# Will this change to a Trainium2 kernel pass its check?

The kernel runs 3 model parts in a row (olmo, olmoed, whisper) on the 8 cores of one Trainium2 chip. It is written with Tile and Bass and kept as a source tree under src/, which a build step joins into one file. The check builds it, runs it in the instruction-level simulator with the race detector on, and compares the outputs with a reference. The source before the change passes.

## The change

~~~diff
--- a/src/olmo/buffers.py
+++ b/src/olmo/buffers.py
@@ -7,7 +7,7 @@
 g_m2 512 all.first join
 g_m2_rows 512 join olmoed.experts
 xT0 4096 qkv join
-xT1 4096 qkv mlp
+xT1 4096 qkv join1
 rope_same 4096 qkv qkv1
 rope_other 4096 qkv qkv1
 qk_stat0 32 qkv qkv
@@ -17,40 +17,40 @@
 turned10 512 qkv qkv
 turned01 512 qkv1 attend1
 turned11 512 qkv1 attend1
-v0 512 qkv1 proj1
-v1 512 attend proj1
+v0 512 qkv1 join
+v1 512 attend join
 qT0 512 qkv attend
 kT0 512 qkv attend1
 qT1 512 attend attend1
 kT1 512 attend attend1
-sm_s 1024 attend proj1 2
-sm_e 512 attend proj1 2
-sm_p 512 attend proj1 2
-sm_top 32 attend proj1 2
-sm_bias 32 attend proj1 2
-sm_total 32 attend proj1 2
-sm_inv 32 attend proj1 2
+sm_s 1024 attend join 2
+sm_e 512 attend join 2
+sm_p 512 attend join 2
+sm_top 32 attend join 2
+sm_bias 32 attend join 2
+sm_total 32 attend join 2
+sm_inv 32 attend join 2
 qk_scale0 32 attend attend
 qk_scale1 32 attend1 attend1
 pT0 512 attend attend
-pT1 1024 attend1 proj1
+pT1 1024 attend1 join
 mix0 512 attend proj
-mix1 512 attend1 join
-y_sq0 512 proj proj1
+mix1 512 attend1 proj1
+y_sq0 512 proj join
 y_own0 512 proj join
 y_sum0 32 proj join
-y_sq1 512 proj1 join
-y_own1 512 proj1 mlp
-y_sum1 32 proj1 mlp
-scaled 1024 join mlp
-x1T0 1024 join join1 4
-x1T1 1024 mlp olmoed.attend 4
-hid0 2048 mlp finish
-hid1 2048 mlp olmoed.attend
-part0 1024 mlp finish 4
+y_sq1 512 proj1 join1
+y_own1 512 proj1 join1
+y_sum1 32 proj1 join1
+scaled 1024 join join1
+x1T0 1024 join proj1 4
+x1T1 1024 join1 olmoed.attend 4
+hid0 2048 mlp join1
+hid1 2048 join1 olmoed.attend
+part0 1024 proj1 finish 4
 part1 1024 finish olmoed.experts 4
-x1_own0 512 mlp finish
-x1_own1 512 mlp olmoed.finish
+x1_own0 512 proj1 finish
+x1_own1 512 join1 olmoed.experts
 z_part 32 finish olmoed.finish 2
 z_base 32 finish olmoed.finish 2
 z_root 32 finish olmoed.finish 2
--- a/src/schedule.py
+++ b/src/schedule.py
@@ -81,27 +81,30 @@
         k.stream.run(1, after=k.exchange.arrival["mixes0"])
     with k.stage("olmo", "attend1"):
         mix(k, c1, exps, v)
-    with k.stage("olmo", "proj1"):
-        join.send_output(k, c1, project_out(k, c1, w["o"]), small["olmo"]["g_a2"])
-        k.stream.forget("olmo_o")
     with k.stage("olmo", "join"):
         k.warm(1500)
         gain = k.sb("g_m2_rows", [P, 256], BF)
         spread_rows(k, gain[:], small["olmo"]["g_m2"][:])
         m0 = mlp.Mlp(k, c0, join.join(k, c0, xT[0]))
-        k.stream.run(14, after=k.exchange.arrival["y_sums0"])
+        k.stream.run(13, after=k.exchange.arrival["y_sums0"])
     with k.stage("olmo", "mlp"):
         rows = [m0.first_block(0)]
-        m1 = mlp.Mlp(k, c1, join.join(k, c1, xT[1]))
-        k.filler.add("mlp1", m1.steps())
-        own = [own_rows(k, f"x1_own{m.ch.tb}", m.x1T) for m in (m0, m1)]
+    with k.stage("olmo", "proj1"):
+        join.send_output(k, c1, project_out(k, c1, w["o"]), small["olmo"]["g_a2"])
+        k.stream.forget("olmo_o")
+        k.stream.run(1)
+    with k.stage("olmo", "mlp"):
         rows.append(m0.first_block(1))
+        own = [own_rows(k, "x1_own0", m0.x1T)]
         for i in range(2):
             m0.flip(i, rows[i])
         with k.stage("olmoed", "enter"):
             small["olmoed"]["g_a_rows"] = k.sb("g_a_rows", [P, 256], BF)
             spread_rows(k, small["olmoed"]["g_a_rows"][:], small["olmoed"]["g_a"][:])
         m0.first_down()
+        m1 = mlp.Mlp(k, c1, join.join(k, c1, xT[1]))
+        own.append(own_rows(k, "x1_own1", m1.x1T))
+        k.filler.add("mlp1", m1.steps())
     with k.stage("olmo", "finish"):
         k.fill(11000)
         x2 = finish.finish(k, c0, own[0], gain)
--- a/src/stages.py
+++ b/src/stages.py
@@ -1,6 +1,6 @@
 STAGES = [
     "all.first",
-    *(f"olmo.{s}" for s in ("enter", "qkv", "qkv1", "attend", "attend1", "proj", "proj1", "join", "mlp", "join1", "finish")),
+    *(f"olmo.{s}" for s in ("enter", "qkv", "qkv1", "attend", "attend1", "proj", "join", "mlp", "proj1", "join1", "finish")),
     *(f"olmoed.{s}" for s in ("enter", "qkv", "attend", "proj", "join", "experts", "sums", "finish")),
     *(f"whisper.{s}" for s in ("enter", "selfattn", "selfout", "cross", "crossout", "mlp", "down")),
     "all.last",
~~~

## Review

The diff moves proj1 behind join and the first mlp block in src/schedule.py, lowers one k.stream.run count from 14 to 13 and adds a k.stream.run(1). This reads the lines around that hunk: which stream.run, forget and filler calls stand before and after the moved stage, and does the stage join1 named in the diff occur there?

~~~text
$ cat -n src/schedule.py | sed -n '43,122p'
43	    c0, c1 = Chain(OLMO, 0), Chain(OLMO, 1)
44	    k.stream.run(7)
45	    small_loads(k, small, vec)
46	    k.sp_pid()
47	    w = {n: cut(k.stream.get(f"olmo_{n}"), 16, 256) for n in "qkv"}
48	    with k.stage("olmo", "qkv"):
49	        k.warm(3000)
50	        xT = [enter.flip_prompt(k, small["olmo"]["x"][0], 0)]
51	        tables = make_tables(k, OLMO, small["olmo"]["gain"], small["olmo"]["turn"])
52	        h0 = lambda kt: xT[0][:, kt]
53	        h1 = lambda kt: xT[1][:, kt]
54	        stat = [k.sb(f"qk_stat{tb}", [P, 2]) for tb in range(2)]
55	        rows = k.sb("k_rows", [P, 2 * P])
56	        k.warm(2000)
57	        tq = qkv.turned(k, c0, 0, qkv.project(k, h0, w["q"]), stat[0], tables)
58	        k.warm(1500)
59	        tk = qkv.turned(k, c0, 1, qkv.project(k, h0, w["k"]), stat[0], tables)
60	        qkv.send_stat(k, c0, stat[0])
61	        xT.append(enter.flip_prompt(k, small["olmo"]["x"][1], 1))
62	        q1 = qkv.project(k, h1, w["q"])
63	        qT, kT = zip(flip_both(k, c0, tq, tk))
64	        k1 = qkv.project(k, h1, w["k"])
65	    with k.stage("olmo", "qkv1"):
66	        tq, tk = qkv.turned(k, c1, 0, q1, stat[1], tables), qkv.turned(k, c1, 1, k1, stat[1], tables)
67	        qkv.send_stat(k, c1, stat[1])
68	        v = [values(k, c0, h0, w["v"])]
69	        k.warm(1500)
70	    with k.stage("olmo", "attend"):
71	        mix(k, c0, exponentials(k, c0, qT[0], kT, rows), v)
72	        w["o"] = cut(k.stream.get("olmo_o"), 16, 256)
73	    with k.stage("olmo", "attend1"):
74	        q1T, k1T = flip_both(k, c1, tq, tk)
75	        v.append(values(k, c1, h1, w["v"]))
76	        exps = exponentials(k, c1, q1T, [kT[0], k1T], rows)
77	        k.stream.forget("olmo_q", "olmo_k", "olmo_v")
78	    with k.stage("olmo", "proj"):
79	        k.warm(1000)
80	        join.send_output(k, c0, project_out(k, c0, w["o"]), small["olmo"]["g_a2"])
81	        k.stream.run(1, after=k.exchange.arrival["mixes0"])
82	    with k.stage("olmo", "attend1"):
83	        mix(k, c1, exps, v)
84	    with k.stage("olmo", "proj1"):
85	        join.send_output(k, c1, project_out(k, c1, w["o"]), small["olmo"]["g_a2"])
86	        k.stream.forget("olmo_o")
87	    with k.stage("olmo", "join"):
88	        k.warm(1500)
89	        gain = k.sb("g_m2_rows", [P, 256], BF)
90	        spread_rows(k, gain[:], small["olmo"]["g_m2"][:])
91	        m0 = mlp.Mlp(k, c0, join.join(k, c0, xT[0]))
92	        k.stream.run(14, after=k.exchange.arrival["y_sums0"])
93	    with k.stage("olmo", "mlp"):
94	        rows = [m0.first_block(0)]
95	        m1 = mlp.Mlp(k, c1, join.join(k, c1, xT[1]))
96	        k.filler.add("mlp1", m1.steps())
97	        own = [own_rows(k, f"x1_own{m.ch.tb}", m.x1T) for m in (m0, m1)]
98	        rows.append(m0.first_block(1))
99	        for i in range(2):
100	            m0.flip(i, rows[i])
101	        with k.stage("olmoed", "enter"):
102	            small["olmoed"]["g_a_rows"] = k.sb("g_a_rows", [P, 256], BF)
103	            spread_rows(k, small["olmoed"]["g_a_rows"][:], small["olmoed"]["g_a"][:])
104	        m0.first_down()
105	    with k.stage("olmo", "finish"):
106	        k.fill(11000)
107	        x2 = finish.finish(k, c0, own[0], gain)
108	        k.stream.run(3, after=k.exchange.arrival["parts0"])
109	        return x2, m1, lambda: second_block(k, c1, own[1], gain)
110	def second_block(k, ch, own, gain):
111	    with k.stage("olmo", "finish1"):
112	        x2 = finish.finish(k, ch, own, gain)
113	        k.exchange.gather("y0_rows1", x2[:], ROWS, j=8, i=16)
114	def olmoed(k, small, vec, x2, m1, second, add_memory):
115	    c = Chain(OLMOED, 0)
116	    with k.stage("olmoed", "enter"):
117	        e_enter.send_input(k, OLMOED, x2, small["g_a_rows"])
118	        tables = make_tables(k, OLMOED, small["gain"], small["turn"])
119	        k.fill(7500)
120	        hT = e_enter.receive_input(k)
121	        h = lambda kt: hT[:, kt]
122	        k.stream.run(2, after=k.exchange.arrival["hT"])
~~~

Lines 84-92 show forget("olmo_o") standing before run(14) in the old order; with the change run(13) comes before forget and run(1) after it. The stage join1 is not in lines 43-122. This follows stream.run and forget: where is the stream class defined, and which stream calls does all of src/ hold?

~~~text
$ grep -rnE 'stream\b|def (forget|run|get|slot|first_block|first_down|steps)\b|join1|proj1' src
src/olmoed/experts.py:10:        slots = {w: [k.stream.get(f"olmoed_{w}{e}{h}") for h in range(2)] for w in ("gate", "up")}
src/olmoed/experts.py:14:        k.stream.forget(*(f"olmoed_{w}{e}{h}" for w in ("gate", "up") for h in range(2)))
src/olmoed/experts.py:15:        k.stream.run(LOADS[e])
src/olmoed/experts.py:22:    k.pipeline.partial_sums(parts, hid, [k.stream.get(n) for n in names], 16, lambda n, part: send_piece(k, "parts", part, n))
src/olmoed/experts.py:23:    k.stream.forget(*names)
src/olmoed/plan.py:12:        k.stream.add(f"olmoed_{n}", shard(k.ins[f"olmoed_w_{n}"][:, :]))
src/olmoed/plan.py:13:    k.stream.add("olmoed_o", by_head(k.ins["olmoed_w_o"][:, :]))
src/olmoed/plan.py:18:                k.stream.add(f"olmoed_{w}{e}{h}", rows(k.ins[f"olmoed_w_{w}"][e], 4 * h, 4, 512))
src/olmoed/plan.py:22:            k.stream.add(f"olmoed_down{e}{h}", tall(k.ins["olmoed_w_down"][e], 2 * h, 2))
src/stages.py:3:    *(f"olmo.{s}" for s in ("enter", "qkv", "qkv1", "attend", "attend1", "proj", "proj1", "join", "mlp", "join1", "finish")),
src/whisper/mlp.py:8:    w = [cut(k.stream.get("wh_up0"), 6, 640), cut(k.stream.get("wh_up1"), 4, 640)]
src/whisper/mlp.py:26:    k.stream.forget("wh_up0", "wh_up1")
src/whisper/mlp.py:30:    w = [cut(k.stream.get(f"wh_down{i}"), 20, 160) for i in range(2)]
src/whisper/mlp.py:37:    k.stream.forget("wh_down0", "wh_down1")
src/whisper/plan.py:19:        k.stream.add("wh_ckv", lambda: head_loads(k, 0, "w_ck") + head_loads(k, 1, "w_cv"))
src/whisper/plan.py:22:        k.stream.add(f"wh_mem{i}", [((lambda s, f=f: cut(s, 3, 1280)[:, f]), mem[:, f]) for f in range(3)])
src/whisper/plan.py:24:    add = k.stream.add
src/whisper/memory.py:8:    def steps(self, k, cfg, vec):
src/whisper/memory.py:13:            mem = cut(k.stream.get(f"wh_mem{ch}"), 3, 1280)
src/whisper/memory.py:14:            w = [head_cols(k.stream.get("wh_ckv"), i) for i in range(2)]
src/whisper/memory.py:21:            k.stream.forget(f"wh_mem{ch}")
src/whisper/memory.py:38:        k.stream.forget("wh_ckv")
src/schedule.py:44:    k.stream.run(7)
src/schedule.py:47:    w = {n: cut(k.stream.get(f"olmo_{n}"), 16, 256) for n in "qkv"}
src/schedule.py:72:        w["o"] = cut(k.stream.get("olmo_o"), 16, 256)
src/schedule.py:77:        k.stream.forget("olmo_q", "olmo_k", "olmo_v")
src/schedule.py:81:        k.stream.run(1, after=k.exchange.arrival["mixes0"])
src/schedule.py:84:    with k.stage("olmo", "proj1"):
src/schedule.py:86:        k.stream.forget("olmo_o")
src/schedule.py:92:        k.stream.run(14, after=k.exchange.arrival["y_sums0"])
src/schedule.py:108:        k.stream.run(3, after=k.exchange.arrival["parts0"])
src/schedule.py:122:        k.stream.run(2, after=k.exchange.arrival["hT"])
src/schedule.py:123:    w = {n: cut(k.stream.get(f"olmoed_{n}"), 16, 256) for n in "qkvo"}
src/schedule.py:135:        k.stream.forget("olmoed_q", "olmoed_k", "olmoed_v")
src/schedule.py:136:        k.stream.run(2, after=k.exchange.arrival["qk_stats"])
src/schedule.py:140:        k.stream.forget("olmoed_o")
src/schedule.py:141:        k.stream.run(1, after=k.exchange.arrival["mixes"])
src/schedule.py:145:        k.stream.run(8, after=k.exchange.arrival["y_sums"])
src/schedule.py:153:        k.stream.run(4)
src/schedule.py:160:        k.stream.run(2, after=k.exchange.arrival["parts"])
(77 lines in all)
~~~

The printed part shows stream.run calls in src/schedule.py and src/olmoed/experts.py and adds in src/olmoed/plan.py and src/whisper/plan.py, but it stops at 40 of 77 lines and does not show the stream class. This continues from those names: where are run, forget, add and get defined, and in which lines is a stream or ring constructed?

~~~text
$ grep -rnE 'def (forget|run|get|add|stage|fill|first_block|first_down|steps|sb|join|own_rows|send_output|project_out|gather|partial_sums)\(|[sS]tream\(|stream import|plan import|\.plan\(' src
src/olmoed/join.py:12:def join(k, ch, gain):
src/whisper/memory.py:4:from src.whisper.plan import head_cols
src/whisper/memory.py:8:    def steps(self, k, cfg, vec):
src/whisper/heads.py:22:def project_out(k, name, w_out, bias):
src/schedule.py:201:def plan_stream(k, small):
src/schedule.py:202:    olmo_plan.plan(k, OLMO, small["olmo"])
src/schedule.py:208:def run(tc, ins, outs):
src/schedule.py:222:            plan_stream(k, small)
src/common/proj.py:3:def project_out(k, ch, w):
src/common/owners.py:9:def own_rows(k, tag, xT):
src/common/filler.py:5:    def add(self, name, steps):
src/common/filler.py:8:    def fill(self, ns):
src/common/gated.py:24:def partial_sums(k, parts, hid, w, kts):
src/common/stream.py:12:    def add(self, name, parts):
src/common/stream.py:16:    def run(self, slots, after=None):
src/common/stream.py:37:    def get(self, name):
src/common/stream.py:39:    def forget(self, *names):
src/common/exchange.py:13:    def gather(self, name, src, pattern, at=None, **sizes):
src/common/pipeline.py:33:    def partial_sums(self, parts, hid, slots, kts, send):
src/common/kernel.py:8:from src.common.stream import Stream
src/common/kernel.py:16:        self.stream = Stream(self, stack)
src/common/kernel.py:31:    def stage(self, layer, name):
src/common/kernel.py:36:    def sb(self, tag, shape, dtype=F32):
src/common/kernel.py:42:    def fill(self, ns):
src/olmo/mlp.py:18:    def first_block(self, i):
src/olmo/mlp.py:20:    def first_down(self):
src/olmo/mlp.py:38:    def steps(self):
src/olmo/join.py:4:def send_output(k, ch, y, gain):
src/olmo/join.py:12:def join(k, ch, xT):
~~~

The last lines put run, add, get and forget at src/common/stream.py lines 12 to 39, built from src/common/kernel.py line 16. This reads the class: what does a run count consume, how is a slot placed in SBUF, and what must have been forgotten before a slot is loaded again?

~~~text
$ cat -n src/common/stream.py | sed -n '1,50p'
1	from src.common.order import wait_for
2	from src.common.types import BF, P
3	SLOTS = 18
4	SLOT = 4096
5	RUN = 2048
6	class Stream:
7	    def __init__(self, k, stack):
8	        self.k = k
9	        self.pool = stack.enter_context(k.tc.sbuf_pool(name="ring", bufs=SLOTS))
10	        self.landed = [k.tc.alloc_semaphore(f"landed{i}") for i in range(SLOTS)]
11	        self.items, self.slots, self.next, self.turn, self.gate = [], {}, 0, 0, None
12	    def add(self, name, parts):
13	        self.items.append((name, parts))
14	    def small(self, load):
15	        self.items.append((None, load))
16	    def run(self, slots, after=None):
17	        self.gate = after or self.gate
18	        while self.next < len(self.items) and (slots or self.items[self.next][0] is None):
19	            name, what = self.items[self.next]
20	            self.next += 1
21	            if name is None:
22	                what()
23	            else:
24	                self._load(name, what)
25	                slots -= 1
26	    def _load(self, name, parts):
27	        parts = parts() if callable(parts) else parts
28	        slot, sem = self.pool.tile([P, SLOT], BF, tag="slot", name=f"w_{name}"), self.landed[self.turn % SLOTS]
29	        self.turn += 1
30	        with self.k.tc.tile_critical(name=f"load_{name}", done={(sem, 16 * len(parts)): [slot]}) as section:
31	            for view, src in parts:
32	                self.k.nc.sync.dma_start(out=view(slot), in_=src, max_dma_last_dim=RUN).then_inc(sem, 16)
33	        if self.gate is not None:
34	            wait_for(self.k.tc, section, self.gate, "keeps the DMA engines free for an exchange")
35	            self.gate = None
36	        self.slots[name] = slot
37	    def get(self, name):
38	        return self.slots[name]
39	    def forget(self, *names):
40	        for name in names:
41	            del self.slots[name]
~~~

The earlier grep named src/olmoed/plan.py lines 12 to 22 as holders of stream.add for the second layer, while src/schedule.py line 202 calls olmo_plan.plan first. This reads the second layer's plan: in which order are the parts added, and how many slots does each take?

~~~text
$ cat -n src/olmoed/plan.py | sed -n '1,30p'
1	from src.common.rope import load_tables
2	from src.common.slots import by_head, rows, shard, tall
3	from src.common.types import P
4	def load_vectors(k, cfg, small):
5	    ins, queue = k.ins, k.nc.sync
6	    load_tables(k, cfg, small["gain"], small["turn"], queue)
7	    queue.dma_start(out=small["g_a"][:], in_=ins["olmoed_g_a"][:].rearrange("(j c) -> j c", j=8))
8	    queue.dma_start(out=small["g_m"][:].rearrange("p (r b) -> p r b", b=2), in_=ins["olmoed_g_m"][:].rearrange("(r p b) -> p r b", p=P, b=2))
9	    queue.dma_start(out=small["gates_bf"][:], in_=ins["olmoed_gates"][:, :])
10	def plan_attention(k):
11	    for n in ("q", "k", "v"):
12	        k.stream.add(f"olmoed_{n}", shard(k.ins[f"olmoed_w_{n}"][:, :]))
13	    k.stream.add("olmoed_o", by_head(k.ins["olmoed_w_o"][:, :]))
14	def plan_products(k, experts):
15	    for e in experts:
16	        for w in ("gate", "up"):
17	            for h in range(2):
18	                k.stream.add(f"olmoed_{w}{e}{h}", rows(k.ins[f"olmoed_w_{w}"][e], 4 * h, 4, 512))
19	def plan_sums(k, experts):
20	    for e in experts:
21	        for h in range(2):
22	            k.stream.add(f"olmoed_down{e}{h}", tall(k.ins["olmoed_w_down"][e], 2 * h, 2))
~~~

The call olmo_plan.plan at src/schedule.py line 202 points to the plan of the first layer, whose file name is likely src/olmo/plan.py after the pattern of src/olmoed/plan.py. This reads it: which names stand seventh, eighth and later in the stream, that is, what do run(7), run(1), run(13) and run(1) load?

~~~text
$ cat -n src/olmo/plan.py | sed -n '1,40p'
1	from src.common.rope import load_tables
2	from src.common.slots import by_head, columns, shard, tall
3	from src.common.types import P
4	def plan(k, cfg, small):
5	    nc, ins, add = k.nc, k.ins, k.stream.add
6	    def prompt(tb, queue):
7	        queue.dma_start(out=small["x"][tb][:], in_=ins["olmo_x"][tb * P : (tb + 1) * P, :])
8	    prompt(0, nc.scalar)
9	    load_tables(k, cfg, small["gain"], small["turn"], nc.scalar)
10	    nc.scalar.dma_start(out=small["g_a2"][:], in_=ins["olmo_g_a2"][:].rearrange("(p b) -> p b", b=2))
11	    nc.scalar.dma_start(out=small["g_m2"][:], in_=ins["olmo_g_m2"][:].rearrange("(j c) -> j c", j=8))
12	    add("olmo_q", shard(ins["olmo_w_q"][:, :]))
13	    add("olmo_k", shard(ins["olmo_w_k"][:, :]))
14	    k.stream.small(lambda: prompt(1, nc.sync))
15	    add("olmo_v", shard(ins["olmo_w_v"][:, :]))
16	    add("olmo_o", by_head(ins["olmo_w_o"][:, :]))
17	    for i in range(2):
18	        for w in ("gate", "up"):
19	            for h in range(2):
20	                add(f"olmo_{w}{i}{h}", columns(ins[f"olmo_w_{w}"][:, 512 * i : 512 * i + 512], 4 * h, 4))
21	    for i in range(4):
22	        add(f"olmo_down{i}", tall(ins["olmo_w_down"][:, :], 2 * i, 2))
~~~

With src/common/stream.py line 9 giving 18 slots and src/olmo/plan.py lines 12-22 giving 16 names in order, the nineteenth to twenty-first loads reuse the slots of olmo_q, olmo_k and olmo_v and the twenty-second that of olmo_o. Open now: slot reuse, sync queue order, and shared bytes from the new lifetimes. This reads src/common/kernel.py, named by the grep: how do sb and stage use the stage ranges?

~~~text
$ cat -n src/common/kernel.py | sed -n '1,65p'
1	from contextlib import ExitStack, contextmanager
2	from src.common.arena import Arena
3	from src.common.banks import Banks
4	from src.common.consts import Consts
5	from src.common.exchange import Exchange
6	from src.common.filler import Filler
7	from src.common.pipeline import Pipeline
8	from src.common.stream import Stream
9	from src.common.types import F32, P
10	WARM = 263
11	class Kernel:
12	    def __init__(self, tc, ins, outs, plans, stack: ExitStack):
13	        self.tc, self.nc, self.ins, self.outs = tc, tc.nc, ins, outs
14	        self.layer, self.pids = "all", {}
15	        self.arena, self.bank_plan = Arena(tc, stack, plans), Banks(tc, stack)
16	        self.stream = Stream(self, stack)
17	        self.exchange = Exchange(self, stack)
18	        self.pipeline = Pipeline(self)
19	        self.filler = Filler()
20	    def make_consts(self):
21	        self.consts = Consts(self)
22	    def sp_pid(self):
23	        if "sp" not in self.pids:
24	            self.pids["sp"] = self.nc.sync.partition_id()
25	        return self.pids["sp"]
26	    def dve_pid(self):
27	        if "dve" not in self.pids:
28	            self.pids["dve"] = self.nc.vector.partition_id()
29	        return self.pids["dve"]
30	    @contextmanager
31	    def stage(self, layer, name):
32	        before, self.layer = self.layer, layer
33	        with self.nc.named_scope(f"{layer}.{name}"):
34	            yield
35	        self.layer = before
36	    def sb(self, tag, shape, dtype=F32):
37	        return self.arena.tile(self.layer, tag, list(shape), dtype)
38	    def ps(self, tag, shape, dtype=F32):
39	        return self.bank_plan.tile(tag, shape, dtype)
40	    def dram(self, name, shape, dtype):
41	        return self.nc.dram_tensor(name, list(shape), dtype)
42	    def fill(self, ns):
43	        self.warm(self.filler.fill(ns))
44	    def warm(self, ns):
45	        if ns < WARM:
46	            return
47	        scratch = self.ps("spare", [P, 512])
48	        for _ in range(int(ns // WARM)):
49	            self.nc.tensor.matmul(scratch[:], self.consts.ident_bf[:], self.consts.pick[:, 0:4].rearrange("p j x i -> p (j x i)"), start=True, stop=True)
~~~

Line 37 of src/common/kernel.py hands every tag to Arena.tile with the layer and not the stage, so the stage in the code does not pick the range. This reads src/common/arena.py, imported at line 2: how does a range such as x1T0 join to proj1 become an offset, may two tags share bytes, and what orders the later tag behind the earlier one?

~~~text
$ cat -n src/common/arena.py | sed -n '1,70p'
1	from src.common.types import BF
2	from src.stages import STAGES
3	GRAIN = 32
4	def up(n):
5	    return (n + GRAIN - 1) // GRAIN * GRAIN
6	class Buffer:
7	    def __init__(self, layer, tag, size, first, last, copies):
8	        self.key, self.size, self.copies = (layer, tag), up(size), copies
9	        self.first, self.last, self.at = STAGES.index(first), STAGES.index(last), None
10	        assert self.first <= self.last, self.key
11	    def meets(self, other):
12	        return self.first <= other.last and other.first <= self.last
13	def read_plan(layer, text):
14	    for line in text.strip().split("\n"):
15	        tag, size, first, last, *more = line.split()
16	        first, last = (s if "." in s else f"{layer}.{s}" for s in (first, last))
17	        yield Buffer(layer, tag, int(size), first, last, int(more[0]) if more else 1)
18	def place(buffers):
19	    placed = []
20	    for b in sorted(buffers, key=lambda b: (-b.size * b.copies, b.first)):
21	        b.at = 0
22	        for other in sorted((o for o in placed if b.meets(o)), key=lambda o: o.at):
23	            if b.at + b.size * b.copies <= other.at:
24	                break
25	            b.at = max(b.at, other.at + other.size * other.copies)
26	        placed.append(b)
27	    return max(b.at + b.size * b.copies for b in placed)
28	class Arena:
29	    def __init__(self, tc, stack, plans):
30	        buffers = [b for layer, text in plans.items() for b in read_plan(layer, text)]
31	        self.size = place(buffers)
32	        self.plan = {b.key: b for b in buffers}
33	        assert len(self.plan) == len(buffers), "a tag is planned twice"
34	        self.pool = stack.enter_context(tc.sbuf_pool(name="arena", bufs=1))
35	        self.count = 0
36	    def tile(self, layer, tag, shape, dtype):
37	        b = self.plan.get((layer, tag)) or self.plan[("all", tag)]
38	        size = 2 if dtype == BF else 4
39	        for n in shape[1:]:
40	            size *= n
41	        assert size <= b.size, f"{b.key}: {size} > {b.size}"
42	        self.count += 1
43	        pad = [128, b.size // (2 if dtype == BF else 4)]
44	        whole = self.pool.tile(pad, dtype, tag=f"{b.key[0]}_{tag}", offset=b.at, bufs=b.copies, name=f"{b.key[0]}_{tag}_{self.count}")
45	        flat = whole[0 : shape[0], 0 : size // (2 if dtype == BF else 4)]
46	        if len(shape) == 2:
47	            return flat
48	        names = "abcdef"[: len(shape) - 1]
49	        return flat.rearrange(f"p ({' '.join(names)}) -> p {' '.join(names)}", **{n: s for n, s in zip(names[:-1], shape[1:-1])})
~~~

src/common/arena.py lines 11-12 and 18-27 let two tags share bytes when their planned stages do not meet, so for a pair that place puts on the same bytes the order in code of the last reads of one and the first write of the other is to be looked at. This reads src/olmo/mlp.py, named by the grep: which tags do first_block, flip, first_down and steps touch, and what do they take from the stream?

~~~text
$ cat -n src/olmo/mlp.py | sed -n '1,60p'
1	from src.common.gated import flip_hidden, gated, partial_sums, send_piece
2	from src.common.slots import cut
3	from src.common.types import BF, P
4	class Mlp:
5	    def __init__(self, k, ch, x1T):
6	        self.k, self.ch, self.x1T = k, ch, x1T
7	        with k.stage("olmo", "mlp"):
8	            self.hid = k.sb(f"hid{ch.tb}", [P, 8, P], BF)
9	    def slots(self, which, i):
10	        return [self.k.stream.get(f"olmo_{which}{i}{h}") for h in range(2)]
11	    def new_parts(self):
12	        with self.k.stage("olmo", "down"):
13	            return [self.k.sb(f"part{self.ch.tb}", [P, 512], BF) for _ in range(4)]
14	    def flip(self, i, rows):
15	        flip_hidden(self.k, self.hid[:, 4 * i : 4 * i + 4], rows)
16	    def send(self, n, part):
17	        send_piece(self.k, f"parts{self.ch.tb}", part, n)
18	    def first_block(self, i):
19	        return self.k.pipeline.gated(self.x1T, self.slots("gate", i), self.slots("up", i), 0.5)
20	    def first_down(self):
21	        self.k.pipeline.partial_sums(self.new_parts(), self.hid, [self.k.stream.get(f"olmo_down{u}") for u in range(4)], 8, self.send)
22	    def block(self, i):
23	        k = self.k
24	        def weight(which):
25	            w = [cut(s, 8, 512) for s in self.slots(which, i)]
26	            return lambda kt: w[kt // 8][:, kt % 8]
27	        rows = yield from gated(k, lambda kt: self.x1T[kt // 4][:, kt % 4], weight("gate"), weight("up"), 0.5)
28	        k.stream.forget(*(f"olmo_{w}{i}{h}" for w in ("gate", "up") for h in range(2)))
29	        yield 300
30	        self.flip(i, rows)
31	        yield 300
32	    def down(self):
33	        k = self.k
34	        self.parts = self.new_parts()
35	        w = [cut(k.stream.get(f"olmo_down{u}"), 2, 2048) for u in range(4)]
36	        yield from partial_sums(k, self.parts, self.hid, lambda kt: w[kt // 2][:, kt % 2], 8)
37	        k.stream.forget(*(f"olmo_down{u}" for u in range(4)))
38	    def steps(self):
39	        for part in (self.block(0), self.block(1), self.down()):
40	            yield from part
41	    def send_all(self):
42	        for n, part in enumerate(self.parts):
43	            self.send(n, part)
~~~

src/olmo/mlp.py shows hid0 written in flip and read in first_down, and rows from first_block(0) held until flip, now across proj1; the tag behind those rows was not shown. Tags listed to proj1 or earlier may end before that. This reads src/olmo/buffers.py from the diff: which tags end at mlp or begin at proj1, above all those of the gated rows?

~~~text
$ cat -n src/olmo/buffers.py | sed -n '1,80p'
1	BUFFERS = """
2	x_nat0 4096 all.first qkv
3	x_nat1 4096 all.first qkv
4	rope_gain 1024 all.first qkv
5	rope_turn 512 all.first qkv
6	g_a2 32 all.first proj1
7	g_m2 512 all.first join
8	g_m2_rows 512 join olmoed.experts
9	xT0 4096 qkv join
10	xT1 4096 qkv mlp
11	rope_same 4096 qkv qkv1
12	rope_other 4096 qkv qkv1
13	qk_stat0 32 qkv qkv
14	qk_stat1 32 qkv qkv1
15	k_rows 1024 qkv attend1
16	turned00 512 qkv qkv
17	turned10 512 qkv qkv
18	turned01 512 qkv1 attend1
19	turned11 512 qkv1 attend1
20	v0 512 qkv1 proj1
21	v1 512 attend proj1
22	qT0 512 qkv attend
23	kT0 512 qkv attend1
24	qT1 512 attend attend1
25	kT1 512 attend attend1
26	sm_s 1024 attend proj1 2
27	sm_e 512 attend proj1 2
28	sm_p 512 attend proj1 2
29	sm_top 32 attend proj1 2
30	sm_bias 32 attend proj1 2
31	sm_total 32 attend proj1 2
32	sm_inv 32 attend proj1 2
33	qk_scale0 32 attend attend
34	qk_scale1 32 attend1 attend1
35	pT0 512 attend attend
36	pT1 1024 attend1 proj1
37	mix0 512 attend proj
38	mix1 512 attend1 join
39	y_sq0 512 proj proj1
40	y_own0 512 proj join
41	y_sum0 32 proj join
42	y_sq1 512 proj1 join
43	y_own1 512 proj1 mlp
44	y_sum1 32 proj1 mlp
45	scaled 1024 join mlp
46	x1T0 1024 join join1 4
47	x1T1 1024 mlp olmoed.attend 4
48	hid0 2048 mlp finish
49	hid1 2048 mlp olmoed.attend
50	part0 1024 mlp finish 4
51	part1 1024 finish olmoed.experts 4
52	x1_own0 512 mlp finish
53	x1_own1 512 mlp olmoed.finish
54	z_part 32 finish olmoed.finish 2
55	z_base 32 finish olmoed.finish 2
56	z_root 32 finish olmoed.finish 2
57	z_scaled 1024 finish olmoed.finish
58	x2_own0 512 finish olmoed.experts
59	x2_own1 512 olmoed.experts whisper.enter
60	"""
~~~

Lines 1-60 show no tag for gated rows, so their plan lies elsewhere; x1_own1 changes its end from olmoed.finish to olmoed.experts, while second_block reads it. From src/schedule.py line 109 and those plan lines: in which olmoed stage is second called?

~~~text
$ grep -rnE 'second\b|second_block|"olmoed", "|^[a-z_0-9]+ [0-9]+ (olmo|all)\.[a-z0-9]+ (olmo|all)|m1\.send_all|\.fill\(|k\.filler|plans = |_BUFFERS|sb\(f?"(gated|rows|g_|sq|hid|h_)' src
src/olmoed/experts.py:6:    gates, hid = k.sb("gates", [P, 4]), k.sb("hid", [P, 16, P], BF)
src/olmoed/enter.py:8:    h = k.sb("h_own", [P, 256], BF)
src/olmoed/enter.py:17:    hT = k.sb("h_flat", [P, 16, P], BF)
src/whisper/selfattn.py:26:    k.fill(1200)
src/whisper/enter.py:16:    h = k.sb("h_own", [P, 256], BF)
src/whisper/buffers.py:2:wh_head_bias 32 all.first all.last
src/whisper/buffers.py:3:wh_row_bias 960 all.first all.last
src/whisper/buffers.py:4:wh_ln 96 all.first all.last
src/whisper/buffers.py:6:wh_up_bias 32 all.first all.last
src/whisper/residual.py:21:    k.fill(1500)
src/schedule.py:89:        gain = k.sb("g_m2_rows", [P, 256], BF)
src/schedule.py:96:        k.filler.add("mlp1", m1.steps())
src/schedule.py:101:        with k.stage("olmoed", "enter"):
src/schedule.py:102:            small["olmoed"]["g_a_rows"] = k.sb("g_a_rows", [P, 256], BF)
src/schedule.py:106:        k.fill(11000)
src/schedule.py:109:        return x2, m1, lambda: second_block(k, c1, own[1], gain)
src/schedule.py:110:def second_block(k, ch, own, gain):
src/schedule.py:114:def olmoed(k, small, vec, x2, m1, second, add_memory):
src/schedule.py:116:    with k.stage("olmoed", "enter"):
src/schedule.py:119:        k.fill(7500)
src/schedule.py:124:    with k.stage("olmoed", "qkv"):
src/schedule.py:132:        k.fill(7000)
src/schedule.py:133:    with k.stage("olmoed", "attend"):
src/schedule.py:137:        k.filler.finish("mlp1")
src/schedule.py:138:    with k.stage("olmoed", "proj"):
src/schedule.py:142:        k.fill(6000)
src/schedule.py:143:    with k.stage("olmoed", "join"):
src/schedule.py:146:    with k.stage("olmoed", "experts"):
src/schedule.py:147:        m1.send_all()
src/schedule.py:151:        hid = experts.experts(k, OLMOED, h2T, small["gates_bf"], {2: second})
src/schedule.py:152:    with k.stage("olmoed", "sums"):
src/schedule.py:156:    with k.stage("olmoed", "finish"):
src/schedule.py:158:        k.fill(7000)
src/schedule.py:166:        k.fill(7500)
src/schedule.py:179:        k.fill(10500)
src/schedule.py:183:        k.fill(5000)
src/schedule.py:186:        k.filler.finish("memory")
src/schedule.py:190:        k.fill(3500)
src/schedule.py:193:        k.fill(3500)
src/schedule.py:197:        k.fill(5500)
(89 lines in all)
~~~

Lines 146-151 hand second to experts.experts inside stage experts, so x1_own1 ends where its reader stands. Still open: whether first_block(0)'s rows hold PSUM across proj1, who counts arrivals, and where fill is called. This continues from Pipeline, project_out, Exchange and Banks: which PSUM tags, arrival semaphores and fills do the lines of src/common name?

~~~text
$ grep -rnE '\.ps\(|alloc_sem|wait_ge|\.fill\(|arrival|bufs=|BANK|": \(?[0-9]|sb\(f?"(g|rows|act)|rows\.append|remote|self\.sems?\b' src/common
src/common/proj.py:5:    y = k.ps("mm", [P, 512])[:, 0:256].rearrange("p (b t) -> p b t", b=2)
src/common/proj.py:12:    sums, out = k.ps("small", [P, P]), k.sb(f"y_sum{ch.sfx}", [P, 1])
src/common/owners.py:5:    z = k.ps("mm", [P, 512])[:, 0:256]
src/common/owners.py:17:    tr = k.ps("tr", [P, 8, P], BF)
src/common/owners.py:24:    tr, out = k.ps("tr", [P, 8, P], BF), k.sb(tag, [P, 16, 16], BF)
src/common/owners.py:30:    n, acc = chunks.shape[0], k.ps("small", [P, 256])
src/common/filler.py:19:            self.fill(1)
src/common/arena.py:34:        self.pool = stack.enter_context(tc.sbuf_pool(name="arena", bufs=1))
src/common/arena.py:44:        whole = self.pool.tile(pad, dtype, tag=f"{b.key[0]}_{tag}", offset=b.at, bufs=b.copies, name=f"{b.key[0]}_{tag}_{self.count}")
src/common/banks.py:3:    "mm": (0, 1, 4),
src/common/banks.py:4:    "spare": (4, 1, 1),
src/common/banks.py:5:    "tr": (5, 1, 2),
src/common/banks.py:6:    "small": (7, 1, 1),
src/common/banks.py:8:BANK = 2048
src/common/banks.py:11:        self.pool = stack.enter_context(tc.psum_pool(name="banks", bufs=1))
src/common/banks.py:16:        n = banks * BANK // (4 if dtype == F32 else 2)
src/common/banks.py:17:        whole = self.pool.tile([128, n], dtype, tag=tag, offset=first * BANK, bufs=copies, name=f"{tag}_{self.count}")
src/common/gated.py:12:        acc.append(k.ps("mm", [P, 512]))
src/common/gated.py:20:    tr = k.ps("tr", [P, 8, P], BF)
src/common/gated.py:27:        y = k.ps("mm", [P, 512])
src/common/stream.py:9:        self.pool = stack.enter_context(k.tc.sbuf_pool(name="ring", bufs=SLOTS))
src/common/stream.py:10:        self.landed = [k.tc.alloc_semaphore(f"landed{i}") for i in range(SLOTS)]
src/common/consts.py:30:        self.group = sb("group", [P, 8, 16])
src/common/rope.py:10:    rows = k.ps("mm", [P, 512])
src/common/attention.py:4:    tr = k.ps("tr", [P, 8, P], BF)
src/common/attention.py:13:        s = k.ps("mm", [P, 512])[:, 0:n]
src/common/attention.py:35:        tr = k.ps("tr", [P, 8, P], BF)
src/common/attention.py:41:    acc, out = k.ps("mm", [P, 512]), k.sb(f"mix{ch.sfx}", [P, 2, P], BF)
src/common/boxes.py:3:    "mixes0": (0, 256), "parts0": (0, 256), "x2T": (0, 32), "wh_mixes1": (0, 192), "wh_out": (0, 160),
src/common/boxes.py:4:    "mixes1": (1, 256), "parts1": (1, 256), "wh_rows1": (1, 160), "wh_hids2": (1, 96),
src/common/boxes.py:5:    "ys0": (2, 256), "mixes": (2, 256), "wh_in": (2, 160), "wh_mixes2": (2, 192), "wh_hids1": (2, 192),
src/common/boxes.py:6:    "ys1": (3, 256), "x1s": (3, 256), "wh_rows2": (3, 160),
src/common/boxes.py:7:    "hT": (4, 256), "parts": (4, 256), "wh_hids0": (4, 192),
src/common/boxes.py:10:STATS = {"qk_stats0": 2, "qk_stats1": 2, "qk_stats": 2, "y_sums0": 1, "y_sums1": 1, "y_sums": 1, "wh_stats1": 6, "wh_stats2": 6}
src/common/exchange.py:8:        self.sems, self.due = dict(zip(self.inbox, self.cc.sems)), dict.fromkeys(self.inbox, 0)
src/common/exchange.py:9:        self.arrival = {}
src/common/exchange.py:12:        self.due[name] += self.cc.remote_dma_broadcast_einops(dst, src, remote_sem=self.sems[name], **word)
src/common/exchange.py:19:        self.arrival[name] = self.cc.wait_inc(self.sems[name], self.due.pop(name), acquire=[box])
src/common/qkv.py:8:    acc = k.ps("mm", [P, 512])
src/common/pipeline.py:7:        self.sets = [{n: k.tc.alloc_semaphore(f"pipe_{n}{i}") for n in ("gate", "up", "act", "mid", "out")} for i in range(2)]
(52 lines in all)
~~~

The lines answer in part: project_out, accumulators and own_rows draw mm, tr and small banks, of which mm has 4 copies, tr 2 and small 1; arrivals are keyed by name, and parts0 shares box 0 with mixes0. The fill lines were not shown for every file, and the bodies of src/common/pipeline.py and src/olmo/join.py stay unread. The question for the check is whether the later proj1 and the new stage order leave a hazard that these lines do not close.

## Verdict

1. The change puts proj1 after join(c0) and first_block(0), moves join(c1) behind first_down, splits run(14) into 13 and 1, and changes planned tile ranges, some to shorter (x1_own1) and some to longer ones (xT1, mix1).
2. Ring: src/common/stream.py has 18 slots and run(7) plus run(1) load eight. run(13) ends at load 21, on the slot of olmo_v, forgotten at line 77 of src/schedule.py. Load 22 reuses the slot of olmo_o; run(1) follows project_out of c1 and forget. The count stays 22 before run(3). This risk weighs most, and it closes.
3. Arena: overlap follows STAGES. x1T0 is last read by own_rows and first_block(1), before join(c1) opens x1T1 and Mlp opens hid1, which start at join1. hid0 is read in first_down, before finish. x1_own1 ends at experts, where line 151 hands over second.
4. Gated rows now live across proj1. Their tag was not printed; the steps of m1 likely use it until olmoed.attend, so its range likely spans proj1. This is open, and small.
5. Exchange: parts0 reuses box 0 of mixes0. Its sends follow join(c0), which needs y0 from peers that have read mixes0, likely safe. ys1 has box 3; x1s reuses it much later, likely after join(c1) on every core.
6. Pipeline semaphore sets: the order first_block(0), first_block(1), first_down is unchanged. The bodies stay unread, so this is open, with low weight.

Forecast: passes.

## The check

~~~text
tile_stack_olmo_olmoed_whisper.py: 51 modules, 1629 lines
Relative error of output 0 in the simulator: 5.200e-03
Relative error of output 1 in the simulator: 6.083e-03
Relative error of output 2 in the simulator: 7.068e-03
1 passed
~~~

## What the pass rests on

The changed kernel passed, with run(14) split into run(13) and run(1). With an unsplit run(14) in the place of run(13), load 22 would stand in the source ahead of the project_out of c1 that reads olmo_o. This follows the ring's pool.tile at src/common/stream.py line 28 into the library: when is a rotating slot released?

~~~text
$ grep -rnE 'release|waiting for tile slot|rotat|bufs' lib/concourse/tile.py
(library or docs, not printed)
~~~

Those lines of lib/concourse/tile.py speak, among other things, of buffers released to another core and of auto_bufs, and do not show when a ring slot is released; they name a file tile_pool_trace.rs. This asks the documentation pages: what do they say of a slot's release and of a tile that is used after a later tile took its slot?

~~~text
$ grep -rnE 'tile slot|slot.*releas|releas.*slot|released|deadlock.*(slot|bufs|tile)|bufs.*(deadlock|wait)' docs
(library or docs, not printed)
~~~

The documentation grep pointed to docs/trainium-docs/programming-models/02-tile.md lines 36 and 48, on released pools and tiles placed by offset, but those lines do not show the end of a ring slot. This reads around them: what may an offset tile that is reused too early do?

~~~text
$ cat -n docs/trainium-docs/programming-models/02-tile.md | sed -n '22,68p'
(library or docs, not printed)
~~~

Lines 48 and 62 of docs/trainium-docs/programming-models/02-tile.md bear on this: by line 48, for a tile placed with offset=, the first write is held back until every use of tiles written before on those bytes is over; by line 62, one instruction that has its input in one tile and its output in another on the same bytes is refused at the compile as a deadlock. The pair x1T0 and x1T1 in src/olmo/buffers.py no longer meets. From place in src/common/arena.py: which other planned tiles have 4096 bytes or more, or copies, and could push x1T1 off those bytes?

~~~text
$ grep -rnE '^[a-zA-Z_0-9]+ ([4-9][0-9]{3}|[0-9]{5,}) |^[a-zA-Z_0-9]+ (1024|2048|[0-9]{4}) [^ ]+ [^ ]+ [0-9]+$' src
src/olmoed/buffers.py:16:h_flat 4096 enter qkv
src/olmoed/buffers.py:37:h2T 1024 join experts 4
src/olmoed/buffers.py:39:hid 4096 experts sums
src/olmoed/buffers.py:40:part 1024 sums finish 4
src/whisper/buffers.py:9:wh_keys 9216 olmoed.finish cross
src/whisper/buffers.py:10:wh_values 4704 olmoed.finish cross
src/whisper/buffers.py:11:wh_memT 7680 olmoed.finish selfout
src/whisper/buffers.py:22:wh_hT 1920 enter down 2
src/whisper/buffers.py:44:wh_p 2304 cross cross 2
src/common/plan.py:27:hid_rows 1024 olmo.mlp olmoed.experts 2
src/common/plan.py:28:box0 4096 all.first all.last
src/common/plan.py:29:box1 4096 all.first all.last
src/common/plan.py:30:box2 4096 all.first all.last
src/common/plan.py:31:box3 4096 all.first all.last
src/common/plan.py:32:box4 4096 all.first all.last
src/olmo/buffers.py:2:x_nat0 4096 all.first qkv
src/olmo/buffers.py:3:x_nat1 4096 all.first qkv
src/olmo/buffers.py:9:xT0 4096 qkv join
src/olmo/buffers.py:10:xT1 4096 qkv join1
src/olmo/buffers.py:11:rope_same 4096 qkv qkv1
src/olmo/buffers.py:12:rope_other 4096 qkv qkv1
src/olmo/buffers.py:26:sm_s 1024 attend join 2
src/olmo/buffers.py:46:x1T0 1024 join proj1 4
src/olmo/buffers.py:47:x1T1 1024 join1 olmoed.attend 4
src/olmo/buffers.py:50:part0 1024 proj1 finish 4
src/olmo/buffers.py:51:part1 1024 finish olmoed.experts 4
~~~

By the printed sizes and place, x_nat0 and x_nat1 take 0 and 4096, xT0 8192, xT1 12288; x1T0 then takes 0, part0 4096 and x1T1 again 0, so x1T0 and x1T1 share bytes 0 to 4095. From the call own_rows in the hunk: which engine reads x1T in src/common/owners.py, so that a read of x1T1 ahead of first_block(1) would block?

~~~text
$ cat -n src/common/owners.py | sed -n '1,34p'
1	import concourse.bass as bass
2	from src.common.pe import accumulate
3	from src.common.types import BF, P
4	def summed(k, parts):
5	    z = k.ps("mm", [P, 512])[:, 0:256]
6	    pick = k.consts.pick[:].rearrange("p j x i -> p j (x i)")
7	    accumulate(k.nc, z, ((pick[:, j], parts[:, 256 * j : 256 * j + 256]) for j in range(8)))
8	    return z
9	def own_rows(k, tag, xT):
10	    nc = k.nc
11	    mine, rows = k.sb("own_cols", [P, 2, 8, 16], BF), k.sb(tag, [P, 256], BF)
12	    tiles = xT if isinstance(xT, list) else [xT]
13	    n = 8 // len(tiles)
14	    for q, x in enumerate(tiles):
15	        own = x[:, :, bass.ds(k.dve_pid() * 16, 16)]
16	        nc.vector.tensor_copy(mine[:, :, n * q : n * q + n], own.rearrange("p (j b) i -> p b j i", b=2))
17	    tr = k.ps("tr", [P, 8, P], BF)
18	    for b in range(2):
19	        nc.tensor.transpose(tr[:, b], mine[:, b].rearrange("p j i -> p (j i)"), k.consts.ident_bf[:])
20	    nc.scalar.copy(rows[:].rearrange("p (c b) -> p b c", b=2), tr[:, 0:2])
21	    return rows
22	def flipped(k, tag, rows):
23	    nc = k.nc
24	    tr, out = k.ps("tr", [P, 8, P], BF), k.sb(tag, [P, 16, 16], BF)
25	    for b in range(2):
26	        nc.tensor.transpose(tr[:, b], rows.rearrange("p (c b) -> p b c", b=2)[:, b], k.consts.ident_bf[:])
27	    nc.vector.tensor_copy(out[:].rearrange("p (j b) i -> p b j i", b=2), tr[:, 0:2].rearrange("p b (j i) -> p b j i", i=16))
28	    return out
29	def spread_rows(k, out, chunks):
30	    n, acc = chunks.shape[0], k.ps("small", [P, 256])
31	    k.nc.tensor.matmul(acc[:], k.consts.spread[0:n], chunks, start=True, stop=True)
32	    k.nc.scalar.copy(out, acc[:])
~~~

src/common/owners.py lines 11-20 show a vector copy from x1T into own_cols, then transposes on the tensor engine, so with own_rows of c1 ahead of first_block(1), the vector copies that read x1T1 and the transposes that read own_cols both come first in the source. With x1T0 and x1T1 on bytes 0 to 4095, the question is whether moving join and own_rows of c1 ahead of the last reads of x1T0 leaves the build without an order.

The placement by src/common/arena.py gives x1T0 and x1T1 the same 4096 bytes, because x1T0 ends at proj1 and x1T1 starts at join1. Safety then likely rests on first_block(1) and own_rows of x1T0 standing before join of c1 in src/schedule.py. With join and own_rows of c1 ahead of them, the first write of x1T1 waits for the last reads of x1T0, while those reads stand behind the copy and transposes that need x1T1. The build should find that cycle and refuse the kernel as a deadlock.

~~~diff
--- a/src/schedule.py
+++ b/src/schedule.py
@@ -94,16 +94,16 @@
         k.stream.forget("olmo_o")
         k.stream.run(1)
     with k.stage("olmo", "mlp"):
+        m1 = mlp.Mlp(k, c1, join.join(k, c1, xT[1]))
+        own1 = own_rows(k, "x1_own1", m1.x1T)
         rows.append(m0.first_block(1))
-        own = [own_rows(k, "x1_own0", m0.x1T)]
+        own = [own_rows(k, "x1_own0", m0.x1T), own1]
         for i in range(2):
             m0.flip(i, rows[i])
         with k.stage("olmoed", "enter"):
             small["olmoed"]["g_a_rows"] = k.sb("g_a_rows", [P, 256], BF)
             spread_rows(k, small["olmoed"]["g_a_rows"][:], small["olmoed"]["g_a"][:])
         m0.first_down()
-        m1 = mlp.Mlp(k, c1, join.join(k, c1, xT[1]))
-        own.append(own_rows(k, "x1_own1", m1.x1T))
         k.filler.add("mlp1", m1.steps())
     with k.stage("olmo", "finish"):
         k.fill(11000)
~~~

Likely a deadlock at the build: Tile's scheduler should report instructions or tile slots waiting on each other, with the first write of x1T1 waiting for the readers of x1T0, before any simulator run.

~~~text
tile_stack_olmo_olmoed_whisper.py: 51 modules, 1629 lines
E   concourse.bass_interp.DeadlockException: Deadlock detected!
E   Tile w_olmoed_up00_1186 (needed by I-3423, InstRemoteWaitInc from src/common/stream.py:30) is waiting for a slot of tag 'slot' of pool 'ring' (bufs=18); all of that tag's slots are held by w_olmo_down0_772, w_olmo_down1_778, w_olmo_down2_784, w_olmo_down3_790, w_olmo_gate00_211, w_olmo_gate01_217, w_olmo_gate10_748, w_olmo_gate11_754, w_olmo_up00_223, w_olmo_up01_675, w_olmo_up10_760, w_olmo_up11_766, w_olmoed_gate00_816, w_olmoed_gate01_922, w_olmoed_k_801, w_olmoed_o_811, w_olmoed_q_796, w_olmoed_v_806.
E   Tile olmo_x1T1_143_944 (needed by I-946, InstTensorTensor from src/olmo/join.py:24) is waiting for a slot of tag 'olmo_x1T1' of pool 'arena' (bufs=4); live tiles on the bytes of that tag's free slots: olmo_x1T0_125_731, olmo_x1T0_127_735, olmo_x1T0_129_739, olmo_x1T0_131_743.
E   If the tiles on a line above must be live at the same time, raise bufs= for their tag or give some of them another tag.
E   If tiles on the same bytes must be live at the same time, give one of them other bytes, for example with offset= or a larger ring window.
Core 0 deadlocked waiting for tile slot w_olmoed_up00_1186 (space=SB, bytes=1048576, tag=Some("slot_ring_101")) in I-3423
Core 0 deadlocked waiting for tile slot olmo_x1T1_143_944 (space=SB, bytes=131072, tag=Some("olmo_x1T1_arena_95")) in I-946
(cores stuck: [0]; every core's waits and its program are in check.log)
1 failed
~~~

## Why

In src/olmo/buffers.py the change ends x1T0 at proj1 and starts x1T1 at join1, and place in src/common/arena.py puts both on the same bytes. In src/schedule.py first_block(1) and own_rows of x1T0 stand ahead of join of c1, and the kernel passed. With join, Mlp and own_rows of c1 moved ahead of those reads, Tile's scheduler stopped at the build: x1T1, needed at src/olmo/join.py line 24, waited on bytes of four live x1T0 tiles. The message also lists a ring slot wait of w_olmoed_up00. The try moved the calls together and isolates none; the split of stream.run was not tested.

In these versions, join of c1 ahead of the last reads of x1T0 passed where the two planned ranges met and deadlocked where they did not; there, the version with those reads first passed.

Read before the verdict: src/schedule.py:43-122, src/common/stream.py:1-50, src/olmoed/plan.py:1-30, src/olmo/plan.py:1-40, src/common/kernel.py:1-65, src/common/arena.py:1-70, src/olmo/mlp.py:1-60, src/olmo/buffers.py:1-80.
